# Will this change to a Trainium2 kernel pass its check?

The kernel runs 3 model parts in a row (w2v, aftf, olmo1) on the 8 cores of one Trainium2 chip. It is written with Tile and Bass and kept as a source tree under src/, which a build step joins into one file. The check builds it, runs it in the instruction-level simulator with the race detector on, and compares the outputs with a reference. The source before the change passes.

## The change

~~~diff
--- a/src/aftf/features.py
+++ b/src/aftf/features.py
@@ -24,7 +24,7 @@
         ps = self._project(1, 4)
         self.env.nc.vector.scalar_tensor_tensor(self.held[:], ps[:], self.env.cols["aftf_b_v"][:, 0:1], self.heavy[:], ALU.add, ALU.mult)
     def gates(self):
-        nc, ps, half = self.env.nc, self._project(2, 6), self.columns["half_bq"]
+        nc, ps, half = self.env.nc, self._project(2, 3), self.columns["half_bq"]
         nc.gpsimd.tensor_scalar(half[:], self.env.cols["aftf_b_q"][:, 0:1], 0.5, None, ALU.mult)
         nc.scalar.activation(self.gate[:], ps[:], ACT.Tanh, bias=half[:], scale=0.5)
         nc.gpsimd.tensor_scalar(self.gate[:], self.gate[:], 1.0, 0.5, ALU.add, ALU.mult)
@@ -35,7 +35,7 @@
             self.env.nc.tensor.transpose(ps[:, t, :], x[:, t * P : (t + 1) * P], self.env.consts.identity[:])
         return ps
     def turns(self):
-        den, num = self._turn(self.heavy, "den", 3), self._turn(self.held, "num", 4)
+        den, num = self._turn(self.heavy, "den", 4), self._turn(self.held, "num", 3)
         self.env.nc.scalar.copy(self.rows["den"][:], den[:])
         self.env.nc.vector.tensor_copy(self.rows["num"][:], num[:])
     def _sum(self, name, bank):
@@ -46,9 +46,9 @@
         return acc
     def mix(self, out):
         nc = self.env.nc
-        den = self._sum("den", 3)
+        den = self._sum("den", 4)
         nc.vector.reciprocal(self.inv[:], den[:])
-        num = self._sum("num", 4)
+        num = self._sum("num", 3)
         nc.vector.tensor_tensor(self.gated[:], num[:], self.gate[:], ALU.mult)
         nc.vector.tensor_tensor(out, self.gated[:], self.inv[:], ALU.mult)
 
--- a/src/common/columns.py
+++ b/src/common/columns.py
@@ -1,19 +1,23 @@
 from src.common.base import BF16, F32, P
+from src.common.stream import fetch
 class Columns:
     def __init__(self):
-        self.views, self.tiles = {}, {}
+        self.views, self.tiles, self.staged = {}, {}, {}
     def load(self, env, space, bank, group, names, queue):
-        nc = env.nc
         rows = {n: env.ins[n].shape[0] // P for n in names}
         total = sum(rows.values())
         assert total <= P, (group, total)
         turned = self.tiles[group] = env.hold.tile([P, total], F32, f"cols_{group}")
         stage = space.tile([total, P], BF16, f"rows_{group}")
-        at = 0
+        at, transfers = 0, []
         for n in names:
-            queue.dma_start(stage[at : at + rows[n], :], env.ins[n][:].rearrange("(r c) -> r c", c=P))
+            transfers.append((stage[at : at + rows[n], :], env.ins[n][:].rearrange("(r c) -> r c", c=P)))
             self.views[n] = turned[:, at : at + rows[n]]
             at += rows[n]
+        fetch(env, env.tc.alloc_semaphore(f"cols_{group}"), stage, transfers, queue)
+        self.staged[group] = (stage, turned, total, bank)
+    def turn(self, env, group):
+        nc, (stage, turned, total, bank) = env.nc, self.staged.pop(group)
         ps = env.arena.bank(bank, [P, total], BF16, f"turn_{group}")
         nc.tensor.transpose(ps[:], stage[:], env.consts.identity[:total, :total])
         nc.vector.tensor_copy(turned[:], ps[:])
--- a/src/common/mlp.py
+++ b/src/common/mlp.py
@@ -10,20 +10,24 @@
         loads.append(up[:, :, j * BLOCK : (j + 1) * BLOCK])
         loads.append(down[:, j * TILES : (j + 1) * TILES, :])
     return loads
-class GeluMlp:
+class Pass:
     LEAD = 2
-    def __init__(self, env, blocks, h, b_up, acc, ups, hids, release):
-        self.env, self.blocks, self.h, self.b_up, self.acc = env, blocks, h, b_up, acc
+    def __init__(self, env, blocks, h, b_up, acc, ups, hids, js=range(HID // BLOCK), cols=slice(None), release=True):
+        self.env, self.blocks, self.h, self.b_up, self.acc, self.cols = env, blocks, h, b_up, acc, cols
         self.ups, self.hids, self.release, self.at, self.open = ups, hids, release, 0, {}
+        self.tiles = [j * TILES + i for j in js for i in range(TILES)]
     def left(self):
-        return HID_TILES + self.LEAD - self.at
+        return len(self.tiles) + self.LEAD - self.at
     def step(self, count=1):
         for _ in range(min(count, self.left())):
-            if self.at < HID_TILES:
-                self._up(self.at)
+            if self.at < len(self.tiles):
+                self._up(self.tiles[self.at])
             if self.at >= self.LEAD:
-                self._down(self.at - self.LEAD)
+                self._down(self.tiles[self.at - self.LEAD])
             self.at += 1
+    def run(self):
+        self.step(self.left())
+        return self
     def _up(self, t):
         nc, (j, i), ps = self.env.nc, divmod(t, TILES), self.ups()
         w = self.blocks[2 * j].view
@@ -36,7 +40,8 @@
         w = self.blocks[2 * j + 1].view
         for m in range(KT):
             start = t == 0 and self.acc.opens_bank(m)
-            nc.tensor.matmul(self.acc[m], w[:, i, m * P : (m + 1) * P], hid[:], start=start, stop=t == HID_TILES - 1, skip_group_check=True)
+            out = self.acc[m][:, self.cols]
+            nc.tensor.matmul(out, w[:, i, m * P : (m + 1) * P], hid[:], start=start, stop=t == HID_TILES - 1, skip_group_check=True)
         if self.release and i == TILES - 1:
             self.blocks[2 * j].done()
             self.blocks[2 * j + 1].done()
--- a/src/common/stream.py
+++ b/src/common/stream.py
@@ -11,9 +11,14 @@
         return one
     def done(self):
         self.stream.release(self)
+def fetch(env, sem, tile, transfers, queue=None):
+    with env.tc.tile_critical(name="fetch", done={(sem, 16 * len(transfers)): [tile]}):
+        for dst, src in transfers:
+            (queue or env.nc.sync).dma_start(dst, src).then_inc(sem, 16)
 class Stream:
     def __init__(self, env, slots):
         self.env, self.slots, self.blocks, self.loaded, self.freed = env, slots, [], 0, 0
+        self.sems = [env.tc.alloc_semaphore(f"slot{i}") for i in range(SLOTS)]
     def plan(self, loads):
         new = [Block(self, src if isinstance(src, list) else [src]) for src in loads]
         self.blocks += new
@@ -25,8 +30,8 @@
             for src in block.srcs:
                 _, k, n = src.shape
                 block.views.append(slot[:, at : at + k * n].rearrange("p (k n) -> p k n", k=k))
-                self.env.nc.sync.dma_start(block.views[-1], src)
                 at += k * n
+            fetch(self.env, self.sems[self.loaded % SLOTS], slot, list(zip(block.views, block.srcs)))
             self.loaded += 1
     def release(self, block):
         block.over = True
--- /dev/null
+++ b/src/common/warm.py
@@ -0,0 +1,8 @@
+from src.common.base import BANK, F32, P
+def warm(env, bank, us):
+    mean = env.consts.mean[:]
+    moving = mean.unsqueeze(1).broadcast_to([P, BANK // P, P])
+    ps = env.arena.bank(bank, [P, BANK], F32, "warm_ps")
+    for _ in range(round(us / 0.265)):
+        env.nc.tensor.matmul(ps[:].rearrange("p (t c) -> p t c", c=P), mean, moving, start=True, stop=True)
+
--- a/src/schedule.py
+++ b/src/schedule.py
@@ -12,10 +12,11 @@
 from src.common.env import Env
 from src.common.exchange import session
 from src.common.lands import FirstLands, LastLands
-from src.common.mlp import GeluMlp
+from src.common.mlp import Pass
 from src.common.project import Accumulators
 from src.common.rows import to_rows
 from src.common.stream import SLOT, Stream
+from src.common.warm import warm
 from src.olmo1 import config as olmo1_config
 from src.olmo1 import entry, finish, glu
 from src.olmo1 import loads as olmo1_loads
@@ -23,13 +24,13 @@
 from src.w2v import loads as w2v_loads
 from src.w2v import output, own
 from src.w2v.attend import attend
-from src.w2v.config import NEXT, OWN, REST
+from src.w2v.config import FULL, NEXT, OWN, REST
 def run(tc, ins, outs):
     with ExitStack() as st:
         env = Env(tc, tc.nc, ins, outs)
         env.arena = Arena(st, tc)
         env.hold = env.arena.space("hold")
-        st.enter_context(tc.manual_schedule(engines={ENG.PE}))
+        st.enter_context(tc.manual_schedule(engines={ENG.PE, ENG.SP}))
         env.consts, env.cols = Consts(env), Columns()
         env.stream = Stream(env, env.arena.space("ring").turns(SLOTS, [P, SLOT], BF16, "slot"))
         plan = env.stream.plan
@@ -48,34 +49,43 @@
     nc, arena = env.nc, env.arena
     w2v, aftf, _ = weights
     side = arena.space("lands", skip=12 * 1024)
-    side_rows = env.hold
+    rows, held = env.hold, {}
     def first_columns():
-        env.cols.load(env, side_rows, 5, "w2v_first", w2v_config.FIRST_VECTORS, nc.scalar)
-    attend(env, first_columns, w2v, lands.mix)
-    env.cols.load(env, side_rows, 6, "w2v", w2v_config.VECTORS, nc.gpsimd)
-    env.cols.load(env, side_rows, 7, "rest", aftf_config.VECTORS + olmo1_config.VECTORS, nc.gpsimd)
-    near = Near(env, side)
+        env.cols.load(env, rows, 5, "w2v_first", w2v_config.FIRST_VECTORS, nc.scalar)
+    def more_loads():
+        env.cols.load(env, rows, 6, "w2v", w2v_config.VECTORS, nc.sync)
+        env.cols.load(env, rows, 7, "rest", aftf_config.VECTORS + olmo1_config.VECTORS, nc.sync)
+        held["near"] = Near(env, side)
+        held["rows"] = own.load_rows(env, side)
+    attend(env, first_columns, more_loads, w2v, lands.mix)
+    env.cols.turn(env, "w2v")
+    env.cols.turn(env, "rest")
+    near = held["near"]
     near.exponentials()
+    warm(env, 4, 2.5)
     near.turn()
     tail = arena.space("work")
     z = tail.tile([P, KT, OWN], F32, "w2v_z")
     h2 = tail.tile([P, KT, OWN], BF16, "w2v_h2")
     y = env.hold.tile([P, KT, OWN], BF16, "y0")
-    hids = [tail.turns(4, [P, c.stop - c.start], BF16, f"w2v_hid{i}") for i, c in enumerate((NEXT, REST))]
+    every = slice(0, OWN)
+    hids = {c.stop: tail.turns(4, [P, c.stop - c.start], BF16, f"w2v_hid{c.start}_{c.stop}") for c in (NEXT, REST)}
     scratch = tail.over()
     zb = scratch.tile([P, KT, OWN], BF16, "w2v_zb")
-    res = own.residual(env, scratch)
+    res = own.residual(env, scratch, *held["rows"])
+    warm(env, 4, 2.5)
     own.out_project(env, w2v.w_o, lands.mix, res, z, zb)
+    wide_hids = scratch.turns(4, [P, OWN], BF16, "w2v_hid")
     own.norm(env, scratch, z, zb, h2)
-    def mlp(cols, banks, hid, release):
-        n = cols.stop - cols.start
-        ups = arena.banks((0, 1, 2), [P, n], F32, "w2v_up_ps")
-        acc = Accumulators(env, banks, n, f"w2v_acc{n}_")
-        return GeluMlp(env, w2v.mlp, h2[:, :, cols], env.cols["w2v_b_up"], acc, ups, hid, release), acc
-    first, first_acc = mlp(NEXT, (6,), hids[0], False)
-    rest, rest_acc = mlp(REST, (5, 7), hids[1], True)
-    first.step(first.left())
-    output.add_up(env, first_acc, z, y, NEXT)
+    acc = Accumulators(env, (5, 6, 7), OWN, "w2v_acc")
+    def mlp(js, cols, hid, release):
+        ups = arena.banks((0, 1, 2), [P, cols.stop - cols.start], F32, "w2v_up_ps")
+        return Pass(env, w2v.mlp, h2[:, :, cols], env.cols["w2v_b_up"], acc, ups, hid, js, cols, release)
+    mlp(range(0, FULL), every, wide_hids, True).run()
+    own.add_bias(env, z)
+    mlp(range(FULL, 8), NEXT, hids[NEXT.stop], False).run()
+    rest = mlp(range(FULL, 8), REST, hids[REST.stop], True)
+    output.add_up(env, acc, z, y, NEXT)
     rows = tail.over()
     x = y[:, :, NEXT]
     a = tail.over()
@@ -86,7 +96,7 @@
     norm.mean()
     norm.variance(load, then=tables.GELU)
     aftf_own.gather_norm(env, norm, h, lands.h1)
-    rest.step(12)
+    rest.step(10)
     b = a.over()
     f = Features(env, b, aftf, lands.h1, near.turned)
     f.keys()
@@ -97,22 +107,23 @@
     rest.step(2)
     f.mix(mix[:])
     env.links.scatter([(lands.mix1[:], mix[:])], "R p (S a) -> S p R a")
-    rest.step(rest.left())
-    output.add_up(env, rest_acc, z, y, REST)
+    rest.run()
+    output.add_up(env, acc, z, y, REST)
     c = a.over()
     o = aftf_own.Own(env, c, x, aftf.w_o, lands.mix1)
     o.project()
     o.second_norm()
     acc = Accumulators(env, (6,), 64, "aftf_acc")
+    every = slice(0, 64)
     hid = c.turns(4, [P, 64], BF16, "aftf_hid")
     ups = arena.banks((0, 1, 2), [P, 64], F32, "aftf_up_ps")
-    m = GeluMlp(env, aftf.mlp, o.h, env.cols["aftf_b_mup"], acc, ups, hid, True)
+    m = Pass(env, aftf.mlp, o.h, env.cols["aftf_b_mup"], acc, ups, hid)
     m.step(4)
     rows = c.over()
     env.links.gather(output.send_next(env, rows, y, lands.y0) + output.send_rest(env, rows, y, lands.y0), "R t d -> S (R t) d")
-    m.step(m.left())
+    m.run()
     y1 = env.hold.tile([P, KT, 64], BF16, "y1")
-    output.add_up(env, acc, o.z, y1, slice(0, 64))
+    output.add_up(env, acc, o.z, y1, every)
     env.nc.scalar.dma_start(env.outs[0][:, :], lands.y0)
     return y1, rows
 def last_layer(env, weights, lands, y1, tail):
--- a/src/w2v/attend.py
+++ b/src/w2v/attend.py
@@ -1,6 +1,6 @@
 from src.common import tables
-from src.common.base import BF16, P
-from src.w2v.config import HEAD_ROWS, TAIL, TOKENS
+from src.common.base import BF16, CORES, P
+from src.w2v.config import OWN
 from src.w2v.entry import Entry
 from src.w2v.maxima import Maxima
 from src.w2v.mixing import Mixing
@@ -20,17 +20,20 @@
     *(("E", 1, 0, 3), ("E", 1, 0, 4), ("E", 1, 1, 0), ("S", 1, 0), ("E", 1, 1, 1), ("F", 1, 0), ("S", 1, 1), ("E", 1, 1, 2), ("F", 1, 1)),
     *(("E", 1, 1, 3), ("E", 1, 1, 4), ("S", 1, 2), ("S", 1, 3), ("F", 1, 2), ("S", 1, 4), ("F", 1, 3), ("F", 1, 4)),
 ]
-def attend(env, first_columns, weights, own):
+def attend(env, first_columns, more_loads, weights, own):
     tables.switch(env, tables.LOGEXP)
     work, ring = env.arena.space("work"), env.arena.space("ring", skip=env.arena.base_of_slot(8))
     entry = Entry(env, ring)
-    entry.load()
+    first_columns()
+    entry.load(0, 2)
+    env.stream.fill(1)
+    entry.load(2, 5)
     env.stream.fill(8)
-    first_columns()
+    env.cols.turn(env, "w2v_first")
     heads = Heads(env, work)
     proj = Projection(env, ring, weights.qkv, entry.h, heads)
     proj.fold()
-    mix = work.tile([P, TOKENS], BF16, "mix")
+    mix = work.tile([P, CORES, OWN], BF16, "mix")
     maxima = Maxima(env, work, heads)
     mixing = Mixing(env, work, heads, proj.bias[:, 2:3], mix)
     def step(*names):
@@ -51,13 +54,12 @@
     for name in PROJECT:
         step(name)
     weights.qkv.done()
+    more_loads()
     env.stream.fill(16)
     for name in MIX_FIRST:
         step(name)
     mixing.more_banks()
     for name in MIX_SECOND:
         step(name)
-    pattern = "R p (S a) -> S p R a"
-    pairs = [(own[:, :, TAIL:], mix[:, 0:HEAD_ROWS]), (own[:, :, 0:TAIL], mix[:, HEAD_ROWS:TOKENS])]
-    env.links.scatter(pairs, pattern)
+    env.links.scatter([(own[:], mix[:])], "R p S a -> S p R a")
 
--- a/src/w2v/config.py
+++ b/src/w2v/config.py
@@ -15,6 +15,7 @@
 REST = slice(0, TAIL + EVEN)
 NEXT = slice(TAIL + EVEN, OWN)
 HEAD_ROWS = 1024
+FULL = 4
 FIRST_VECTORS = ["w2v_g_a", "w2v_b_a", "w2v_b_q", "w2v_b_k", "w2v_b_v"]
 VECTORS = ["w2v_b_o", "w2v_g_m", "w2v_b_m", "w2v_b_up", "w2v_b_down"]
 
--- a/src/w2v/entry.py
+++ b/src/w2v/entry.py
@@ -1,5 +1,6 @@
 from src.common.base import ALU, BF16, D, KT, P
 from src.common.norm import RowStats
+from src.common.stream import fetch
 from src.w2v.config import EPS, TILES, TOKENS
 ON_POOL = (4, 6, 8)
 class Entry:
@@ -10,10 +11,10 @@
         self.h = space.tile([P, KT, TOKENS], BF16, "h_all")
         self.stats, self.columns = RowStats(env, space, 2, 3), {}
         self.turned = env.arena.banks((0, 1), [P, KT, P], BF16, "turned")
-    def load(self):
+    def load(self, first, last):
         x = self.env.ins["w2v_x"][:, :].rearrange("(i t p) d -> i p t d", p=P, t=2)
-        for i, tile in enumerate(self.x):
-            self.env.nc.sync.dma_start(tile[:], x[i])
+        for i, tile in list(enumerate(self.x))[first:last]:
+            fetch(self.env, self.env.tc.alloc_semaphore(f"x_rows{i}"), tile, [(tile[:], x[i])])
     def turn(self, t):
         nc, x = self.env.nc, self.x[t // 2][:, t % 2, :]
         if t % 2 == 0:
--- a/src/w2v/mixing.py
+++ b/src/w2v/mixing.py
@@ -1,5 +1,5 @@
-from src.common.base import ACT, ALU, BANK, BF16, F32, P
-from src.w2v.config import CHUNKS, E, HEAD_ROWS, HEADS, SCALE, SEG, SEG_TILES, SEGS
+from src.common.base import ACT, ALU, BANK, BF16, CORES, F32, P
+from src.w2v.config import CHUNKS, E, HEADS, SCALE, SEG, SEG_TILES, SEGS, TAIL
 class Mixing:
     def __init__(self, env, space, heads, bias, mix):
         self.env, self.heads, self.bias, self.mix = env, heads, bias, mix
@@ -35,10 +35,13 @@
     def turn(self, s, i):
         nc, rows, tp = self.env.nc, self.open.pop((s, i)), self.turn_ps()
         nc.tensor.transpose(tp[:], rows[:].rearrange("p h e -> p (h e)"), self.env.consts.identity[:])
-        col = s * SEG + i * P
-        dst, src = self.mix[:, col : col + P], tp[:]
-        if col < HEAD_ROWS:
-            dst = dst.rearrange("p (two t) -> p two t", two=2)
-            src = src.rearrange("p (t two) -> p two t", two=2)
+        t = s * SEG_TILES + i
+        if t < CORES:
+            dst = self.mix[:, t, TAIL:].rearrange("p (two t) -> p two t", two=2)
+            src = tp[:].rearrange("p (t two) -> p two t", two=2)
+        else:
+            first = (t - CORES) * (P // TAIL)
+            dst = self.mix[:, first : first + P // TAIL, 0:TAIL]
+            src = tp[:].rearrange("p (o t) -> p o t", t=TAIL)
         nc.scalar.activation(dst, src, ACT.Identity, bias=self.bias)
 
--- a/src/w2v/output.py
+++ b/src/w2v/output.py
@@ -2,7 +2,7 @@
 from src.common.rows import to_rows
 from src.w2v.config import HEAD_ROWS, NEXT, REST, TAIL
 def add_up(env, acc, z, y, cols):
-    acc.drain(lambda ps, m: env.nc.vector.tensor_tensor(y[:, m, cols], ps, z[:, m, cols], ALU.add))
+    acc.drain(lambda ps, m: env.nc.vector.tensor_tensor(y[:, m, cols], ps[:, :, cols], z[:, m, cols], ALU.add))
 def _heads(land, parity):
     return land[0:HEAD_ROWS, :].rearrange("(r two) d -> two r d", two=2)[parity]
 def send_next(env, space, y, land):
--- a/src/w2v/own.py
+++ b/src/w2v/own.py
@@ -5,15 +5,16 @@
 from src.common.project import Accumulators, project
 from src.common.rows import from_rows
 from src.w2v.config import EPS, EVEN, HEAD_ROWS, ODD, OWN, TAIL
-def residual(env, space):
-    nc, b = env.nc, env.cols["w2v_b_o"]
+def load_rows(env, space):
+    pid, x, n = env.nc.sync.partition_id(), env.ins["w2v_x"], EVEN + ODD
+    rows = space.tile([n, D], BF16, "own_rows")
+    env.nc.sync.dma_start(rows[:], x[bass.ds(pid * n, n), :])
+    tail = space.tile([TAIL, D], BF16, "own_tail_rows")
+    env.nc.sync.dma_start(tail[:], x[bass.ds(pid * TAIL + HEAD_ROWS, TAIL), :])
+    return rows, tail
+def residual(env, space, rows, tail):
+    nc, b, n = env.nc, env.cols["w2v_b_o"], EVEN + ODD
     out = space.tile([P, KT, OWN], F32, "w2v_res")
-    pid, x = nc.sync.partition_id(), env.ins["w2v_x"]
-    n = EVEN + ODD
-    rows = space.tile([n, D], BF16, "own_rows")
-    nc.sync.dma_start(rows[:], x[bass.ds(pid * n, n), :])
-    tail = space.tile([TAIL, D], BF16, "own_tail_rows")
-    nc.sync.dma_start(tail[:], x[bass.ds(pid * TAIL + HEAD_ROWS, TAIL), :])
     ps = from_rows(env, 6, tail, TAIL, "own_tail")
     nc.vector.tensor_tensor(out[:, :, 0:TAIL], ps[:], b.unsqueeze(2).broadcast_to([P, KT, TAIL]), ALU.add)
     ps = from_rows(env, 7, rows, n, "own")
@@ -30,11 +31,12 @@
     acc.drain(add)
     for block in w_o:
         block.done()
+def add_bias(env, z):
+    bias = env.cols["w2v_b_down"]
+    env.nc.gpsimd.tensor_tensor(z[:], z[:], bias.unsqueeze(2).broadcast_to([P, KT, OWN]), ALU.add)
 def norm(env, space, z, zb, out):
     fn = FeatureNorm(env, space, 3, z[:], zb, EPS, "w2v_fn", env.cols["w2v_g_m"], env.cols["w2v_b_m"])
     fn.mean()
     fn.variance(then=tables.GELU)
     fn.finish(out)
-    bias = env.cols["w2v_b_down"]
-    env.nc.gpsimd.tensor_tensor(z[:], z[:], bias.unsqueeze(2).broadcast_to([P, KT, OWN]), ALU.add)
 
~~~

## Review

In which order does src/schedule.py place the spaces and issue the exchanges?

~~~text
$ cat -n src/schedule.py | sed -n '24,103p'
24	from src.w2v import output, own
25	from src.w2v.attend import attend
26	from src.w2v.config import NEXT, OWN, REST
27	def run(tc, ins, outs):
28	    with ExitStack() as st:
29	        env = Env(tc, tc.nc, ins, outs)
30	        env.arena = Arena(st, tc)
31	        env.hold = env.arena.space("hold")
32	        st.enter_context(tc.manual_schedule(engines={ENG.PE}))
33	        env.consts, env.cols = Consts(env), Columns()
34	        env.stream = Stream(env, env.arena.space("ring").turns(SLOTS, [P, SLOT], BF16, "slot"))
35	        plan = env.stream.plan
36	        weights = (
37	            w2v_loads.Weights(plan(w2v_loads.loads(ins))),
38	            aftf_loads.Weights(plan(aftf_loads.loads(ins))),
39	            olmo1_loads.Weights(plan(olmo1_loads.loads(ins))),
40	        )
41	        lands = FirstLands(env)
42	        with session(env, lands, 4):
43	            y1, tail = first_layers(env, weights, lands)
44	        lands = LastLands(env)
45	        with session(env, lands, 6):
46	            last_layer(env, weights[2], lands, y1, tail)
47	def first_layers(env, weights, lands):
48	    nc, arena = env.nc, env.arena
49	    w2v, aftf, _ = weights
50	    side = arena.space("lands", skip=12 * 1024)
51	    side_rows = env.hold
52	    def first_columns():
53	        env.cols.load(env, side_rows, 5, "w2v_first", w2v_config.FIRST_VECTORS, nc.scalar)
54	    attend(env, first_columns, w2v, lands.mix)
55	    env.cols.load(env, side_rows, 6, "w2v", w2v_config.VECTORS, nc.gpsimd)
56	    env.cols.load(env, side_rows, 7, "rest", aftf_config.VECTORS + olmo1_config.VECTORS, nc.gpsimd)
57	    near = Near(env, side)
58	    near.exponentials()
59	    near.turn()
60	    tail = arena.space("work")
61	    z = tail.tile([P, KT, OWN], F32, "w2v_z")
62	    h2 = tail.tile([P, KT, OWN], BF16, "w2v_h2")
63	    y = env.hold.tile([P, KT, OWN], BF16, "y0")
64	    hids = [tail.turns(4, [P, c.stop - c.start], BF16, f"w2v_hid{i}") for i, c in enumerate((NEXT, REST))]
65	    scratch = tail.over()
66	    zb = scratch.tile([P, KT, OWN], BF16, "w2v_zb")
67	    res = own.residual(env, scratch)
68	    own.out_project(env, w2v.w_o, lands.mix, res, z, zb)
69	    own.norm(env, scratch, z, zb, h2)
70	    def mlp(cols, banks, hid, release):
71	        n = cols.stop - cols.start
72	        ups = arena.banks((0, 1, 2), [P, n], F32, "w2v_up_ps")
73	        acc = Accumulators(env, banks, n, f"w2v_acc{n}_")
74	        return GeluMlp(env, w2v.mlp, h2[:, :, cols], env.cols["w2v_b_up"], acc, ups, hid, release), acc
75	    first, first_acc = mlp(NEXT, (6,), hids[0], False)
76	    rest, rest_acc = mlp(REST, (5, 7), hids[1], True)
77	    first.step(first.left())
78	    output.add_up(env, first_acc, z, y, NEXT)
79	    rows = tail.over()
80	    x = y[:, :, NEXT]
81	    a = tail.over()
82	    norm = aftf_own.first_norm(env, a, x)
83	    h = a.tile([P, KT, 64], BF16, "aftf_h")
84	    mix = a.tile([P, aftf_config.TOKENS], BF16, "aftf_mix")
85	    load = tables.switch(env, tables.LOGEXP)
86	    norm.mean()
87	    norm.variance(load, then=tables.GELU)
88	    aftf_own.gather_norm(env, norm, h, lands.h1)
89	    rest.step(12)
90	    b = a.over()
91	    f = Features(env, b, aftf, lands.h1, near.turned)
92	    f.keys()
93	    f.values()
94	    f.gates()
95	    rest.step(2)
96	    f.turns()
97	    rest.step(2)
98	    f.mix(mix[:])
99	    env.links.scatter([(lands.mix1[:], mix[:])], "R p (S a) -> S p R a")
100	    rest.step(rest.left())
101	    output.add_up(env, rest_acc, z, y, REST)
102	    c = a.over()
103	    o = aftf_own.Own(env, c, x, aftf.w_o, lands.mix1)
~~~

When does src/common/stream.py load a slot, and what does a release do to the count that picks the new slot semaphore?

~~~text
$ cat -n src/common/stream.py | sed -n '1,37p'
1	from src.common.arena import SLOTS
2	from src.common.base import BF16, P
3	SLOT = 4096
4	class Block:
5	    def __init__(self, stream, srcs):
6	        self.stream, self.srcs, self.views, self.over = stream, srcs, None, False
7	        assert all(s.shape[0] == P for s in srcs) and sum(s.shape[1] * s.shape[2] for s in srcs) <= SLOT
8	    @property
9	    def view(self):
10	        (one,) = self.views
11	        return one
12	    def done(self):
13	        self.stream.release(self)
14	class Stream:
15	    def __init__(self, env, slots):
16	        self.env, self.slots, self.blocks, self.loaded, self.freed = env, slots, [], 0, 0
17	    def plan(self, loads):
18	        new = [Block(self, src if isinstance(src, list) else [src]) for src in loads]
19	        self.blocks += new
20	        return new
21	    def fill(self, upto):
22	        while self.loaded < min(upto, len(self.blocks)):
23	            block = self.blocks[self.loaded]
24	            slot, at, block.views = self.slots(), 0, []
25	            for src in block.srcs:
26	                _, k, n = src.shape
27	                block.views.append(slot[:, at : at + k * n].rearrange("p (k n) -> p k n", k=k))
28	                self.env.nc.sync.dma_start(block.views[-1], src)
29	                at += k * n
30	            self.loaded += 1
31	    def release(self, block):
32	        block.over = True
33	        while self.freed < len(self.blocks) and self.blocks[self.freed].over:
34	            self.freed += 1
35	        self.fill(self.freed + SLOTS)
36	def row_tiles(w):
37	    return w[:, :].rearrange("(k p) n -> p k n", p=P)
~~~

What is the complete order of steps in src/w2v/attend.py, where the change moves the loads of the columns, of near and of the own rows?

~~~text
$ cat -n src/w2v/attend.py | sed -n '1,62p'
1	from src.common import tables
2	from src.common.base import BF16, P
3	from src.w2v.config import HEAD_ROWS, TAIL, TOKENS
4	from src.w2v.entry import Entry
5	from src.w2v.maxima import Maxima
6	from src.w2v.mixing import Mixing
7	from src.w2v.qkv import Heads, Projection
8	PROJECT = [
9	    *(("T", 0), ("T", 1), ("T", 2), ("Q", 0, 0), ("K", 0, 0), ("V", 0, 0), ("T", 3), ("T", 4), ("Q", 0, 1), ("K", 0, 1), ("V", 0, 1)),
10	    *(("T", 5), ("M", 2), ("T", 6), ("M", 2), ("Q", 1, 0), ("M", 2), ("K", 1, 0), ("M", 2), ("V", 1, 0), ("M", 1), ("T", 7), ("R", 0, 0)),
11	    *(("M", 2), ("T", 8), ("M", 2), ("T", 9), ("M", 2), ("Q", 1, 1), ("M", 2), ("K", 1, 1), ("M", 3), ("V", 1, 1)),
12	]
13	MIX_FIRST = [
14	    *(("E", 0, 0, 0), ("R", 0, 1), ("E", 0, 0, 1), ("M", 2), ("E", 0, 0, 2), ("M", 2), ("E", 0, 0, 3), ("M", 2), ("E", 0, 0, 4), ("M", 2)),
15	    *(("E", 0, 1, 0), ("M", 2), ("S", 0, 0), ("E", 0, 1, 1), ("M", 2), ("F", 0, 0), ("S", 0, 1), ("R", 1, 0)),
16	    *(("E", 0, 1, 2), ("M", 2), ("F", 0, 1), ("E", 0, 1, 3), ("M", 2), ("E", 0, 1, 4), ("M", 2), ("M", 2), ("S", 0, 2)),
17	]
18	MIX_SECOND = [
19	    *(("E", 1, 0, 0), ("F", 0, 2), ("S", 0, 3), ("E", 1, 0, 1), ("R", 1, 1), ("F", 0, 3), ("S", 0, 4), ("E", 1, 0, 2), ("F", 0, 4)),
20	    *(("E", 1, 0, 3), ("E", 1, 0, 4), ("E", 1, 1, 0), ("S", 1, 0), ("E", 1, 1, 1), ("F", 1, 0), ("S", 1, 1), ("E", 1, 1, 2), ("F", 1, 1)),
21	    *(("E", 1, 1, 3), ("E", 1, 1, 4), ("S", 1, 2), ("S", 1, 3), ("F", 1, 2), ("S", 1, 4), ("F", 1, 3), ("F", 1, 4)),
22	]
23	def attend(env, first_columns, weights, own):
24	    tables.switch(env, tables.LOGEXP)
25	    work, ring = env.arena.space("work"), env.arena.space("ring", skip=env.arena.base_of_slot(8))
26	    entry = Entry(env, ring)
27	    entry.load()
28	    env.stream.fill(8)
29	    first_columns()
30	    heads = Heads(env, work)
31	    proj = Projection(env, ring, weights.qkv, entry.h, heads)
32	    proj.fold()
33	    mix = work.tile([P, TOKENS], BF16, "mix")
34	    maxima = Maxima(env, work, heads)
35	    mixing = Mixing(env, work, heads, proj.bias[:, 2:3], mix)
36	    def step(*names):
37	        for name in names:
38	            kind, *at = name
39	            steps[kind](*at)
40	    steps = {
41	        "T": entry.turn,
42	        "Q": lambda s, c: proj.queries_or_keys(0, s, c),
43	        "K": lambda s, c: proj.queries_or_keys(1, s, c),
44	        "V": proj.values,
45	        "M": maxima.step,
46	        "R": maxima.rows,
47	        "E": mixing.exponentials,
48	        "S": mixing.sums,
49	        "F": mixing.turn,
50	    }
51	    for name in PROJECT:
52	        step(name)
53	    weights.qkv.done()
54	    env.stream.fill(16)
55	    for name in MIX_FIRST:
56	        step(name)
57	    mixing.more_banks()
58	    for name in MIX_SECOND:
59	        step(name)
60	    pattern = "R p (S a) -> S p R a"
61	    pairs = [(own[:, :, TAIL:], mix[:, 0:HEAD_ROWS]), (own[:, :, 0:TAIL], mix[:, HEAD_ROWS:TOKENS])]
62	    env.links.scatter(pairs, pattern)
~~~

What does src/common/project.py say of drain, of the shape of a bank's view and of opens_bank, which the new single accumulator relies on?

~~~text
$ cat -n src/common/project.py | sed -n '1,19p'
1	from src.common.base import BANK, F32, KT, P
2	class Accumulators:
3	    def __init__(self, env, numbers, n, name):
4	        self.n, self.per = n, BANK // n
5	        assert len(numbers) * self.per >= KT
6	        self.held = [env.arena.bank(b, [P, self.per, n], F32, f"{name}{i}") for i, b in enumerate(numbers)]
7	    def __getitem__(self, m):
8	        return self.held[m // self.per][:, m % self.per, :]
9	    def opens_bank(self, m):
10	        return m % self.per == 0
11	    def drain(self, fn):
12	        for i, bank in enumerate(self.held):
13	            m = slice(i * self.per, min((i + 1) * self.per, KT))
14	            if m.start < KT:
15	                fn(bank[:, : m.stop - m.start, :], m)
16	def project(env, acc, weights, act):
17	    for m in range(KT):
18	        for k in range(KT):
19	            env.nc.tensor.matmul(acc[m], weights(k)[:, m * P : (m + 1) * P], act(k), start=k == 0, stop=k == KT - 1)
~~~

What does src/common/mlp.py do at start, stop and release, given that the change runs three passes over one accumulator?

~~~text
$ cat -n src/common/mlp.py | sed -n '1,42p'
1	from src.common.base import ACT, KT, P
2	from src.common.stream import row_tiles
3	HID = 4096
4	BLOCK = 512
5	TILES = BLOCK // P
6	HID_TILES = HID // P
7	def mlp_loads(w_up, w_down):
8	    up, down, loads = row_tiles(w_up), row_tiles(w_down), []
9	    for j in range(HID // BLOCK):
10	        loads.append(up[:, :, j * BLOCK : (j + 1) * BLOCK])
11	        loads.append(down[:, j * TILES : (j + 1) * TILES, :])
12	    return loads
13	class GeluMlp:
14	    LEAD = 2
15	    def __init__(self, env, blocks, h, b_up, acc, ups, hids, release):
16	        self.env, self.blocks, self.h, self.b_up, self.acc = env, blocks, h, b_up, acc
17	        self.ups, self.hids, self.release, self.at, self.open = ups, hids, release, 0, {}
18	    def left(self):
19	        return HID_TILES + self.LEAD - self.at
20	    def step(self, count=1):
21	        for _ in range(min(count, self.left())):
22	            if self.at < HID_TILES:
23	                self._up(self.at)
24	            if self.at >= self.LEAD:
25	                self._down(self.at - self.LEAD)
26	            self.at += 1
27	    def _up(self, t):
28	        nc, (j, i), ps = self.env.nc, divmod(t, TILES), self.ups()
29	        w = self.blocks[2 * j].view
30	        for k in range(KT):
31	            nc.tensor.matmul(ps[:], w[:, k, i * P : (i + 1) * P], self.h[:, k, :], start=k == 0, stop=k == KT - 1)
32	        hid = self.open[t] = self.hids()
33	        nc.scalar.activation(hid[:], ps[:], ACT.Gelu_apprx_tanh, bias=self.b_up[:, t : t + 1])
34	    def _down(self, t):
35	        nc, (j, i), hid = self.env.nc, divmod(t, TILES), self.open.pop(t)
36	        w = self.blocks[2 * j + 1].view
37	        for m in range(KT):
38	            start = t == 0 and self.acc.opens_bank(m)
39	            nc.tensor.matmul(self.acc[m], w[:, i, m * P : (m + 1) * P], hid[:], start=start, stop=t == HID_TILES - 1, skip_group_check=True)
40	        if self.release and i == TILES - 1:
41	            self.blocks[2 * j].done()
42	            self.blocks[2 * j + 1].done()
~~~

Three accumulator banks 5, 6 and 7 now stay live across the aftf features: which lines of src/ name a PSUM bank besides those?

~~~text
$ grep -rnE '\.banks?\(|_project\(|_turn\(|_sum\(|Accumulators\(|from_rows\(|to_rows\(|FeatureNorm\(|RowStats\(' src
src/olmo1/finish.py:14:    ps = env.arena.bank(4 + t, [P, OUT], F32, "share_ps")
src/olmo1/glu.py:7:    banks = [arena.banks((2 * side, 2 * side + 1), [P, TOKENS], F32, f"glu_ps{side}") for side in range(2)]
src/olmo1/glu.py:25:        ps = env.arena.bank(4 * (1 - t % 2) + c, [P, BANK], F32, "down_ps")
src/olmo1/entry.py:7:    norm = FeatureNorm(env, space, 3, y1[:], y1, EPS, "olmo_fn")
src/schedule.py:68:    own.out_project(env, w2v.w_o, lands.mix, res, z, zb)
src/schedule.py:72:        ups = arena.banks((0, 1, 2), [P, n], F32, "w2v_up_ps")
src/schedule.py:73:        acc = Accumulators(env, banks, n, f"w2v_acc{n}_")
src/schedule.py:106:    acc = Accumulators(env, (6,), 64, "aftf_acc")
src/schedule.py:108:    ups = arena.banks((0, 1, 2), [P, 64], F32, "aftf_up_ps")
src/schedule.py:121:    rows = to_rows(env, tail, 4, y1[:], 64, "y1")
src/common/norm.py:30:        self.stat = lambda what: env.arena.bank(bank, [P, self.n], F32, f"{name}_{what}")
src/common/arena.py:30:        return Turns(lambda i: self.bank(numbers[i % len(numbers)], shape, dtype, name))
src/common/project.py:6:        self.held = [env.arena.bank(b, [P, self.per, n], F32, f"{name}{i}") for i, b in enumerate(numbers)]
src/common/rows.py:2:def to_rows(env, space, bank, y, tokens, name):
src/common/rows.py:4:    ps = env.arena.bank(bank, [tokens, KT, P], BF16, f"{name}_ps")
src/common/rows.py:10:def from_rows(env, bank, x, tokens, name):
src/common/rows.py:11:    ps = env.arena.bank(bank, [P, KT, tokens], BF16, f"{name}_ps")
src/common/columns.py:17:        ps = env.arena.bank(bank, [P, total], BF16, f"turn_{group}")
src/aftf/near.py:20:            ps = self.env.arena.bank(4 + r % 2, [P, TILES, P], BF16, "near_turn")
src/aftf/own.py:7:    return FeatureNorm(env, space, 3, x, x, EPS, "aftf_fn", env.cols["aftf_g_a"], env.cols["aftf_b_a"])
src/aftf/own.py:20:        self.norm = FeatureNorm(env, space, 4, self.z[:], self.zb, EPS, "aftf_fn2", cols["aftf_g_m"], cols["aftf_b_m"])
src/aftf/own.py:23:        acc = Accumulators(self.env, (3,), OWN, "aftf_o_ps")
src/aftf/features.py:11:    def _project(self, j, bank):
src/aftf/features.py:12:        ps = self.env.arena.bank(bank, [P, TOKENS], F32, f"aftf_proj{j}")
src/aftf/features.py:17:        nc, b, ps = self.env.nc, self.env.cols["aftf_b_k"][:, 0:1], self._project(0, 3)
src/aftf/features.py:24:        ps = self._project(1, 4)
src/aftf/features.py:27:        nc, ps, half = self.env.nc, self._project(2, 6), self.columns["half_bq"]
src/aftf/features.py:32:    def _turn(self, x, name, bank):
src/aftf/features.py:33:        ps = self.env.arena.bank(bank, [P, TILES, P], BF16, f"{name}_turn")
src/aftf/features.py:38:        den, num = self._turn(self.heavy, "den", 3), self._turn(self.held, "num", 4)
src/aftf/features.py:41:    def _sum(self, name, bank):
src/aftf/features.py:42:        acc = self.env.arena.bank(bank, [P, TOKENS], F32, f"{name}_ps")
src/aftf/features.py:49:        den = self._sum("den", 3)
src/aftf/features.py:51:        num = self._sum("num", 4)
src/w2v/mixing.py:9:        self.ps = env.arena.banks((0, 2), [P, HEADS, BANK], F32, "exp_ps")
src/w2v/mixing.py:10:        self.sum = env.arena.banks((4,), [P, HEADS, E + 1], F32, "mix_ps")
src/w2v/mixing.py:11:        self.turn_ps = env.arena.banks((5,), [P, P], BF16, "mix_turn")
src/w2v/mixing.py:21:        self.sum = self.env.arena.banks((4, 6), [P, HEADS, E + 1], F32, "mix_ps")
src/w2v/mixing.py:22:        self.turn_ps = self.env.arena.banks((5, 7), [P, P], BF16, "mix_turn")
src/w2v/output.py:9:    odd = to_rows(env, space, 4, y[:, :, NEXT], 64, "y0_odd")
(54 lines in all)
~~~

Banks 3 and 4 serve the aftf features after the change, so banks 5 to 7 stay clear there. Which bytes do the landing tiles take in the zone named lands, where the side space with near and the own rows begins at 12 KiB?

~~~text
$ cat -n src/common/lands.py | sed -n '1,19p'
1	from src.common.base import BF16, CORES, D, KT, P
2	class FirstLands:
3	    def __init__(self, env):
4	        nc, space = env.nc, env.arena.space("lands")
5	        self.mix = space.tile([P, CORES, 160], BF16, "land_mix")
6	        self.h1 = space.tile([P, CORES, KT, 64], BF16, "land_h1")
7	        self.mix1 = space.tile([P, CORES, 64], BF16, "land_mix1")
8	        self.y0 = nc.dram_tensor("land_y0", [1280, D], BF16)[:, :]
9	    def all(self):
10	        return [self.mix[:], self.h1[:], self.mix1[:], self.y0]
11	class LastLands:
12	    def __init__(self, env):
13	        nc, space = env.nc, env.arena.space("lands")
14	        self.unit = space.tile([P, CORES, KT, 64], BF16, "land_unit")
15	        self.share = [space.tile([P, CORES, 256], BF16, f"land_share{t}") for t in range(2)]
16	        self.y2 = [space.tile([P, CORES, 256], BF16, f"land_y2_{t}") for t in range(2)]
17	        self.y1 = nc.dram_tensor("land_y1", [512, D], BF16)[:, :]
18	    def all(self):
19	        return [self.unit[:], *(t[:] for t in self.share), *(t[:] for t in self.y2), self.y1]
~~~

Bytes: 2560 + 8192 + 1024 = 11776 for the landing tiles, under 12288. What do the pages in docs/ say about tile_critical, its done argument and engines scheduled by hand?

~~~text
$ grep -rnE 'tile_critical|manual_schedule|alloc_semaphore' docs
(library or docs, not printed)
~~~

The grep in docs/ pointed to 02-tile.md lines 118 to 194: what do a critical section's done counts and a hand-ordered engine promise and require?

~~~text
$ cat -n docs/trainium-docs/programming-models/02-tile.md | sed -n '116,195p'
(library or docs, not printed)
~~~

A critical section with done adds earlier waits and counts its semaphore from entry, so slots may reload on one semaphore. In src/aftf/features.py, when is each of banks 3 and 4 read for the last time before the next tile on it is written?

~~~text
$ cat -n src/aftf/features.py | sed -n '1,53p'
1	from src.common.base import ACT, ALU, AX, BF16, F32, KT, P
2	from src.aftf.config import TILES, TOKENS
3	class Features:
4	    def __init__(self, env, space, weights, h, near_t):
5	        self.env, self.weights, self.h, self.near_t = env, weights, h, near_t
6	        flat = [P, TOKENS]
7	        self.heavy, self.held = space.tile(flat, BF16, "heavy"), space.tile(flat, BF16, "heavy_v")
8	        self.gate, self.gated, self.inv = (space.tile(flat, F32, n) for n in ("gate", "gated", "den_inv"))
9	        self.rows = {n: space.tile([P, TILES, P], BF16, f"{n}_rows") for n in ("num", "den")}
10	        self.columns = {n: space.tile([P, 1], F32, n) for n in ("k_top", "k_shift", "half_bq")}
11	    def _project(self, j, bank):
12	        ps = self.env.arena.bank(bank, [P, TOKENS], F32, f"aftf_proj{j}")
13	        for k in range(KT):
14	            self.env.nc.tensor.matmul(ps[:], self.weights.kvq.views[j][:, k, :], self.h[:, :, k, :], start=k == 0, stop=k == KT - 1)
15	        return ps
16	    def keys(self):
17	        nc, b, ps = self.env.nc, self.env.cols["aftf_b_k"][:, 0:1], self._project(0, 3)
18	        top, shift = self.columns["k_top"], self.columns["k_shift"]
19	        nc.vector.tensor_reduce(top[:], ps[:], axis=AX.X, op=ALU.max)
20	        nc.vector.tensor_tensor(top[:], top[:], b, ALU.add)
21	        nc.vector.tensor_tensor(shift[:], b, top[:], ALU.subtract)
22	        nc.scalar.activation(self.heavy[:], ps[:], ACT.Exp, bias=shift[:])
23	    def values(self):
24	        ps = self._project(1, 4)
25	        self.env.nc.vector.scalar_tensor_tensor(self.held[:], ps[:], self.env.cols["aftf_b_v"][:, 0:1], self.heavy[:], ALU.add, ALU.mult)
26	    def gates(self):
27	        nc, ps, half = self.env.nc, self._project(2, 6), self.columns["half_bq"]
28	        nc.gpsimd.tensor_scalar(half[:], self.env.cols["aftf_b_q"][:, 0:1], 0.5, None, ALU.mult)
29	        nc.scalar.activation(self.gate[:], ps[:], ACT.Tanh, bias=half[:], scale=0.5)
30	        nc.gpsimd.tensor_scalar(self.gate[:], self.gate[:], 1.0, 0.5, ALU.add, ALU.mult)
31	        self.weights.kvq.done()
32	    def _turn(self, x, name, bank):
33	        ps = self.env.arena.bank(bank, [P, TILES, P], BF16, f"{name}_turn")
34	        for t in range(TILES):
35	            self.env.nc.tensor.transpose(ps[:, t, :], x[:, t * P : (t + 1) * P], self.env.consts.identity[:])
36	        return ps
37	    def turns(self):
38	        den, num = self._turn(self.heavy, "den", 3), self._turn(self.held, "num", 4)
39	        self.env.nc.scalar.copy(self.rows["den"][:], den[:])
40	        self.env.nc.vector.tensor_copy(self.rows["num"][:], num[:])
41	    def _sum(self, name, bank):
42	        acc = self.env.arena.bank(bank, [P, TOKENS], F32, f"{name}_ps")
43	        for r in range(TILES):
44	            c = slice(r * P, TOKENS)
45	            self.env.nc.tensor.matmul(acc[:, c], self.rows[name][:, r, :], self.near_t[:, r, c], start=r == 0, stop=r == TILES - 1, skip_group_check=True)
46	        return acc
47	    def mix(self, out):
48	        nc = self.env.nc
49	        den = self._sum("den", 3)
50	        nc.vector.reciprocal(self.inv[:], den[:])
51	        num = self._sum("num", 4)
52	        nc.vector.tensor_tensor(self.gated[:], num[:], self.gate[:], ALU.mult)
53	        nc.vector.tensor_tensor(out, self.gated[:], self.inv[:], ALU.mult)
~~~

The features read each bank before its next tile. What do the docs say of a PSUM bank that one engine reads while PE accumulates into other columns of it, and of reads before a group has stopped?

~~~text
$ grep -rnE '[Ss]ame (PSUM )?bank|accumulation group|skip_group_check|pending[- ]zero|zero region' docs
(library or docs, not printed)
~~~

Tile serialises two accesses to one PSUM bank within a tensor, unless both are matmuls or PE transposes (02-tile.md 303). Does src/aftf/own.py place or read anything in banks 5 to 7 while the REST pass is open?

~~~text
$ cat -n src/aftf/own.py | sed -n '1,35p'
1	from src.common import tables
2	from src.common.base import ALU, BF16, F32, KT, P
3	from src.common.norm import FeatureNorm
4	from src.common.project import Accumulators, project
5	from src.aftf.config import EPS, OWN
6	def first_norm(env, space, x):
7	    return FeatureNorm(env, space, 3, x, x, EPS, "aftf_fn", env.cols["aftf_g_a"], env.cols["aftf_b_a"])
8	def gather_norm(env, norm, h, land):
9	    norm.finish(h)
10	    flat = "p k t -> p (k t)"
11	    env.links.gather([(land[:].rearrange("p r k t -> p r (k t)"), h[:].rearrange(flat))], "R p f -> S p R f")
12	class Own:
13	    def __init__(self, env, space, x, w_o, mix):
14	        self.env, self.w_o, self.own = env, w_o, mix
15	        wide = [P, KT, OWN]
16	        self.res, self.z = space.tile(wide, F32, "aftf_res"), space.tile(wide, F32, "aftf_z")
17	        self.zb, self.h = space.tile(wide, BF16, "aftf_zb"), space.tile(wide, BF16, "aftf_h2")
18	        env.nc.gpsimd.tensor_tensor(self.res[:], x, env.cols["aftf_b_o"].unsqueeze(2).broadcast_to(wide), ALU.add)
19	        cols = env.cols
20	        self.norm = FeatureNorm(env, space, 4, self.z[:], self.zb, EPS, "aftf_fn2", cols["aftf_g_m"], cols["aftf_b_m"])
21	    def project(self):
22	        nc = self.env.nc
23	        acc = Accumulators(self.env, (3,), OWN, "aftf_o_ps")
24	        project(self.env, acc, lambda k: self.w_o[k // 4].view[:, k % 4, :], lambda k: self.own[:, k, :])
25	        acc.drain(lambda ps, m: nc.vector.tensor_tensor(self.z[:, m, :], ps, self.res[:, m, :], ALU.add))
26	        nc.scalar.copy(self.zb[:], self.z[:])
27	        for block in self.w_o:
28	            block.done()
29	    def second_norm(self):
30	        cols, wide = self.env.cols, [P, KT, OWN]
31	        load = tables.switch(self.env, tables.LOGEXP)
32	        self.norm.mean()
33	        self.norm.variance(load, then=tables.GELU)
34	        self.norm.finish(self.h)
35	        self.env.nc.gpsimd.tensor_tensor(self.z[:], self.z[:], cols["aftf_b_mdown"].unsqueeze(2).broadcast_to(wide), ALU.add)
~~~

The last lines showed aftf/own.py using banks 3 and 4 only.

## Verdict

1. The change gives slot, x and column loads semaphores of their own, orders SP by hand, moves near and the own rows into attend, and keeps one accumulator in banks 5 to 7.
2. Slot loads were ordinary DMAs ordered by Tile. A section with done still waits for earlier users of its tile, counts from entry, and holds an increment until the previous count is complete (02-tile.md 147 to 157). Slot turn and semaphore index both follow the load count.
3. SP order: fills and column loads wait for work traced earlier; qkv.done() requests block 16 and stands behind PROJECT's reads. A cycle is unlikely.
4. Landing tiles end at 11776 bytes, below the side space at 12288.
5. Banks: NEXT and REST use other columns of one bank, start is set only at t == 0, and Tile serialises PE and DVE there. Gates moved from bank 6 to 3; turns and sums use 3 and 4, as does aftf/own.py.
6. The first pass releases eight MLP blocks, j 0 to 3; REST's ten steps finish down tiles 16 to 23 and so release j 4 and 5, ahead of the old schedule.
7. Open: the lowering of the scatter was not read. It likely holds, so the kernel likely passes.

Forecast: passes.

## The check

~~~text
tile_stack_w2v_aftf_olmo1.py: 36 modules, 1096 lines
Relative error of output 0 in the simulator: 3.456e-03
Relative error of output 1 in the simulator: 4.556e-03
Relative error of output 2 in the simulator: 5.575e-03
1 passed
~~~

## What the pass rests on

The check passed with relative errors 3.456e-03, 4.556e-03 and 5.575e-03, so the verdict held; the open points did not fire. The safety chosen for test is the bank of the gates. Does PE still find an order if that product returns to bank 6, where the middle w2v accumulator stays in use?

The changed schedule keeps one accumulator tile in each of banks 5, 6 and 7 from the first MLP pass to the REST add_up. features.gates runs in between, so its product was moved from bank 6 to bank 3. Put back on bank 6, its tile needs the place of w2v_acc1, whose later matmuls stand behind it on PE in rest.step(2), rest.step(2) and rest.run(). PE is ordered by hand, so the gates wait for a release that only later PE instructions and the add_up after them bring: a cycle of waits.

~~~diff
--- a/src/aftf/features.py
+++ b/src/aftf/features.py
@@ -24,7 +24,7 @@
         ps = self._project(1, 4)
         self.env.nc.vector.scalar_tensor_tensor(self.held[:], ps[:], self.env.cols["aftf_b_v"][:, 0:1], self.heavy[:], ALU.add, ALU.mult)
     def gates(self):
-        nc, ps, half = self.env.nc, self._project(2, 3), self.columns["half_bq"]
+        nc, ps, half = self.env.nc, self._project(2, 6), self.columns["half_bq"]
         nc.gpsimd.tensor_scalar(half[:], self.env.cols["aftf_b_q"][:, 0:1], 0.5, None, ALU.mult)
         nc.scalar.activation(self.gate[:], ps[:], ACT.Tanh, bias=half[:], scale=0.5)
         nc.gpsimd.tensor_scalar(self.gate[:], self.gate[:], 1.0, 0.5, ALU.add, ALU.mult)
~~~

Deadlock at the build is likely: Tile's scheduler should stop with core 0 waiting for the tile slot of aftf_proj2 in bank 6, held by w2v_acc1. Then no core should be simulated and no output compared.

~~~text
tile_stack_w2v_aftf_olmo1.py: 36 modules, 1096 lines
E   concourse.bass_interp.DeadlockException: Deadlock detected!
E   Tile slot_2330 (needed by I-3946, InstRemoteWaitInc from src/common/stream.py:15) is waiting for a slot of tag 'offset=204288 bytes=8192 bufs=1 align_bytes=32' of pool 'arena' (bufs=1); all of that tag's slots are held by slot_711.
E   Tile aftf_proj2_2230 (needed by I-2231, InstMatmult from src/aftf/features.py:14) is waiting for a slot of tag 'offset=12288 bytes=2048 bufs=1 align_bytes=32' of pool 'banks' (bufs=1); all of that tag's slots are held by w2v_acc1_1301.
E   Tile aftf_res_2427 (needed by I-2431, InstTensorTensor from src/aftf/own.py:18) is waiting for a slot of tag 'offset=52736 bytes=2048 bufs=1 align_bytes=32' of pool 'arena' (bufs=1); live tiles on the bytes of that tag's free slots: heavy_2197, heavy_v_2198.
E   If the tiles on a line above must be live at the same time, raise bufs= for their tag or give some of them another tag.
E   If tiles on the same bytes must be live at the same time, give one of them other bytes, for example with offset= or a larger ring window.
Core 0 deadlocked waiting for tile slot slot_2330 (space=SB, bytes=1048576, tag=Some("offset=204288 bytes=8192 bufs=1 align_bytes=32_arena_95")) in I-3946
Core 0 deadlocked waiting for tile slot aftf_proj2_2230 (space=PSUM, bytes=262144, tag=Some("offset=12288 bytes=2048 bufs=1 align_bytes=32_banks_98")) in I-2231
Core 0 deadlocked waiting for tile slot aftf_res_2427 (space=SB, bytes=262144, tag=Some("offset=52736 bytes=2048 bufs=1 align_bytes=32_arena_95")) in I-2431
(cores stuck: [0]; every core's waits and its program are in check.log)
1 failed
~~~

## Why

The changed src/schedule.py keeps the w2v accumulators in banks 5, 6 and 7 from the first MLP pass until the REST add_up, and features.gates runs between those points. In the passing run its product aftf_proj2 sits in bank 3. With only that argument put back to 6, Tile's scheduler stopped the build: aftf_proj2 waited for the slot at offset 12288, held by w2v_acc1, while PE was ordered by hand and the remaining REST steps stood behind the gates. That pair of runs isolates the bank choice; no run took away the load semaphores, the SP order or the mix layout. In these runs, the build failed when the gates took the bank of an accumulator already begun and with matmuls still to come on PE, and held when no such accumulator was in their bank.

Read before the verdict: src/schedule.py:24-103, src/common/stream.py:1-37, src/w2v/attend.py:1-62, src/common/project.py:1-19, src/common/mlp.py:1-42, src/common/lands.py:1-19, docs/trainium-docs/programming-models/02-tile.md:116-195, src/aftf/features.py:1-53, src/aftf/own.py:1-35.
